# Will this change to a Trainium2 kernel pass its check?

The kernel runs 3 model parts in a row (unet, mamba780, pythia1b) on the 8 cores of one Trainium2 chip. It is written with Tile and Bass and kept as a source tree under src/, which a build step joins into one file. The check builds it, runs it in the instruction-level simulator with the race detector on, and compares the outputs with a reference. The source before the change passes.

## The change

~~~diff
--- a/src/pythia/attention.py
+++ b/src/pythia/attention.py
@@ -1,13 +1,12 @@
 from src.common.kernel import ACT, ALU, AXIS, BF
 from src.common.stream import RING, TURN, ring
-from src.pythia.config import HEAD, PAST, TOK
+from src.pythia.config import PAST, SCALE, TOK
 from src.pythia.plan import L_VP
 def scores(k, bank_t, bank):
-    s, pe, v, ap, dv = k.sb, k.pe, k.dve, k.sem("pa.pe"), k.sem("pa.dv")
-    qk = s["qk"]
-    v.wait_ge(k.sem("pq.dv"), 4)
-    v.tensor_tensor(s["prod"][:], qk[:, 0], qk[:, 1], ALU.mult).then_inc(dv, 1)
-    pe.wait_ge(k.sem("pq.dv"), 4)
+    s, pe, v, ap, dv, qk = k.sb, k.pe, k.dve, k.sem("pa.pe"), k.sem("pa.dv"), k.sb["qk"]
+    v.wait_ge(k.sem("pq.dv"), 3)
+    v.scalar_tensor_tensor(s["prod"][:], qk[:, 0], SCALE, qk[:, 1], ALU.mult, ALU.mult).then_inc(dv, 1)
+    pe.wait_ge(k.sem("pq.dv"), 3)
     pe.wait_ge(k.sem("pk.ac"), 6)
     for b in range(TOK):
         for m in range(2):
@@ -25,29 +24,39 @@
     v.wait_ge(ap, 2)
     v.tensor_reduce(mx[:, 0:1], bank[0:TOK, 0 : PAST + 1], AXIS.X, ALU.max, negate=True).then_inc(dv, 1)
     a.wait_ge(dv, 3)
-    a.activation(s["pe1"][:], bank[0:TOK, 0 : PAST + 1], ACT.Exp, bias=mx[:, 0:1], accum_out=mx[:, 1:2]).then_inc(k.sem("pa.ac"), 1)
+    a.activation(s["pe1"][:, 0 : PAST + 1], bank[0:TOK, 0 : PAST + 1], ACT.Exp, bias=mx[:, 0:1], accum_out=mx[:, 1:2]).then_inc(k.sem("pa.ac"), 1)
     v.wait_ge(k.sem("pa.ac"), 1)
     v.reciprocal(mx[:, 2:3], mx[:, 1:2]).then_inc(dv, 1)
     v.wait_ge(dv, 4)
-    v.tensor_scalar(s["pn"][:, 0 : PAST + 1], s["pe1"][:], mx[:, 2:3], None, ALU.mult).then_inc(dv, 1)
-    v.tensor_scalar(s["dg24"][:], s["eye"][0:TOK, 0:TOK], s["pe1"][:, PAST : PAST + 1], mx[:, 2:3], ALU.mult, ALU.mult).then_inc(dv, 1)
-def mix(k, bank_p, bank):
+    eye = s["eye"][0:TOK, 0:TOK]
+    v.tensor_scalar(s["dg2"][:, 0], eye, mx[:, 2:3], None, ALU.mult).then_inc(dv, 1)
+    v.scalar_tensor_tensor(s["dg2"][:, 1], eye, mx[:, 2:3], s["pe1"][:, PAST : PAST + 1].to_broadcast([TOK, TOK]), ALU.mult, ALU.mult).then_inc(dv, 1)
+def turn(k, bank_p, bank_d):
     s, pe, v, ap, dv = k.sb, k.pe, k.dve, k.sem("pa.pe"), k.sem("pa.dv")
-    pe.wait_ge(dv, 5)
-    pe.transpose(bank_p[:].bitcast(BF)[:, 0:TOK], s["pn"][:, 0:PAST], s["eye_bf"][0:TOK, 0:TOK]).then_inc(ap, 1)
+    pe.wait_ge(k.sem("pa.ac"), 1)
+    pe.transpose(bank_p[:].bitcast(BF)[:, 0:TOK], s["pe1"][:, 0:PAST], s["eye_bf"][0:TOK, 0:TOK]).then_inc(ap, 1)
     v.wait_ge(ap, 3)
     v.tensor_copy(s["pT"][:], bank_p[:].bitcast(BF)[:, 0:TOK]).then_inc(dv, 1)
     pe.wait_ge(dv, 6)
-    pe.wait_ge(k.sem("pq.ac"), 1)
-    for m in range(2):
-        pe.matmul(bank[:, TOK * m : TOK * m + TOK], s["vn"][:, 128 * m : 128 * m + 128], s["dg24"][:], start=(m == 0), stop=False, skip_group_check=True)
+    pe.matmul(bank_d[:, 0 : 2 * TOK], s["ones_f"][0:TOK, :], s["dg2"][:].rearrange("p i t -> p (i t)")).then_inc(ap, 1)
+    v.wait_ge(ap, 4)
+    v.tensor_copy(s["rp"][:].rearrange("p i t -> p (i t)"), bank_d[:, 0 : 2 * TOK]).then_inc(dv, 1)
+    v.wait_ge(dv, 8)
+    v.wait_ge(k.sem("pq.dv"), 4)
+    v.tensor_tensor(s["vT"][:], s["vT"][:], s["rp"][:, 1].unsqueeze(1).to_broadcast([128, 2, TOK]), ALU.mult).then_inc(dv, 1)
+def mix(k, bank):
+    s, pe, v, ap, dv = k.sb, k.pe, k.dve, k.sem("pa.pe"), k.sem("pa.dv")
     pe.wait_ge(dv, 7)
     pe.wait_ge(ring(k, L_VP), TURN * (L_VP // RING + 1))
     for m in range(2):
         for b in range(TOK):
             mm = pe.matmul(bank[:, TOK * m + b : TOK * m + b + 1], s["vp"][:, b, 128 * m : 128 * m + 128], s["pT"][:, b : b + 1],
-                           start=False, stop=(m * b == TOK - 1), skip_group_check=True)
+                           start=(m + b == 0), stop=(m * b == TOK - 1), skip_group_check=True)
     mm.then_inc(ap, 1)
-    v.wait_ge(ap, 4)
-    v.tensor_copy(s["mixT"][:].rearrange("p m t -> p (m t)"), bank[:, 0 : 2 * TOK]).then_inc(dv, 1)
+    v.wait_ge(ap, 5)
+    v.wait_ge(dv, 9)
+    src = bank[:, 0 : 2 * TOK].rearrange("p (m t) -> p m t", m=2)
+    v.tensor_tensor(s["prod"][:], src, s["rp"][:, 0].unsqueeze(1).to_broadcast([128, 2, TOK]), ALU.mult).then_inc(dv, 1)
+    v.wait_ge(dv, 10)
+    v.tensor_tensor(s["mixT"][:], s["prod"][:], s["vT"][:], ALU.add).then_inc(dv, 1)
 
--- a/src/pythia/config.py
+++ b/src/pythia/config.py
@@ -10,7 +10,7 @@
 SHARD |= {f"pythia1b_{x}": (EIGHT, None) for x in ("w_o", "w_down")}
 SHARD |= {f"pythia1b_{x}": (EIGHT,) for x in ("b_q", "b_k", "b_v", "b_o", "b_up", "b_down")}
 SHARD |= {f"pythia1b_{x}": (None, EIGHT, None, None) for x in ("k_past", "v_past")}
-ROWS = (("g_a", 16), ("b_a", 16), ("g_m", 16), ("b_m", 16), ("b_q", 2), ("b_k", 2), ("b_up", 8), ("b_o", 2), ("b_down", 2))
-G_A, B_A, G_M, B_M, B_Q, B_K, B_UP, B_O, B_DOWN, COS, SIN = 0, 16, 32, 48, 64, 66, 68, 76, 78, 80, 81
-NROWS = 82
+ROWS = (("g_a", 16), ("b_a", 16), ("g_m", 16), ("b_m", 16), ("b_q", 2), ("b_k", 2), ("b_up", 8), ("b_o", 2), ("b_down", 2), ("b_v", 2))
+G_A, B_A, G_M, B_M, B_Q, B_K, B_UP, B_O, B_DOWN, B_V, COS, SIN = 0, 16, 32, 48, 64, 66, 68, 76, 78, 80, 82, 83
+NROWS = 84
 
--- a/src/pythia/ffn.py
+++ b/src/pythia/ffn.py
@@ -2,15 +2,16 @@
 from src.common.stream import RING, TURN, ring
 from src.pythia.config import B_UP, CHUNKS, TOK, UP
 from src.pythia.plan import L_UP0, L_UP1
-def up(k, bank):
+def up(k, bank, blocks):
     s, pe = k.sb, k.pe
     pe.wait_ge(k.sem("pn.m"), 4)
     for load in (L_UP0, L_UP1):
         pe.wait_ge(ring(k, load), TURN * (load // RING + 1))
-    for j in range(UP):
+    for j in blocks:
         for ch in range(CHUNKS):
             mm = pe.matmul(bank[:, TOK * j : TOK * j + TOK], s["wup"][:, ch, 128 * j : 128 * j + 128], s["hm"][:, ch], start=(ch == 0), stop=(ch == 15))
-    mm.then_inc(k.sem("pf.pe"), 1)
+    if UP - 1 in blocks:
+        mm.then_inc(k.sem("pf.pe"), 1)
 def gelu(k, bank):
     s, v, a = k.sb, k.dve, k.act
     v.wait_ge(k.sem("pf.pe"), 1)
--- a/src/pythia/norm.py
+++ b/src/pythia/norm.py
@@ -1,10 +1,12 @@
 from src.common.kernel import ALU, BF
-from src.pythia.config import B_A, B_M, CHUNKS, EPS, G_A, G_M, OWN, TOK
+from src.pythia.config import CHUNKS, EPS, OWN, TOK
 def statistics(k):
     s, v, dv, st = k.sb, k.dve, k.sem("pn.dv"), k.sb["lnst"]
     v.wait_ge(k.sem("mo.r"), 32)
-    for i in range(4):
-        v.bn_stats(st[:, 6 * i : 6 * i + 6], s["xrow"][:, 512 * (i % 3) : 512 * (i % 3) + 512]).then_inc(dv, 1)
+    for i in range(3):
+        v.bn_stats(st[:, 6 * i : 6 * i + 6], s["xrow"][:, 512 * i : 512 * i + 512]).then_inc(dv, 1)
+    v.wait_ge(dv, 1)
+    v.tensor_copy(st[:, 18:24], st[:, 0:6]).then_inc(dv, 1)
     v.wait_ge(dv, 4)
     v.bn_aggr(s["lnmv"][:], st[:]).then_inc(dv, 1)
     v.wait_ge(dv, 5)
@@ -13,29 +15,26 @@
     k.pool.tensor_tensor(s["lnr"][:], s["lnr"][:], s["neghalf"][0:TOK, 0:1], ALU.pow).then_inc(k.sem("pn.pool"), 1)
     v.wait_ge(k.sem("pn.pool"), 1)
     v.tensor_scalar(s["xh"][:], s["xrow"][:], s["lnmv"][:, 0:1], s["lnr"][:, 0:1], ALU.subtract, ALU.mult).then_inc(dv, 1)
-def turn(k, bank_x, bank_h):
-    s, pe, a, tp, ac = k.sb, k.pe, k.act, k.sem("pn.pe"), k.sem("pn.ac")
-    eye = s["eye_bf"][0:TOK, 0:TOK]
-    for src, bank, sem, value in (("xrow", bank_x, "mo.r", 32), ("xh", bank_h, "pn.dv", 7)):
-        pe.wait_ge(k.sem(sem), value)
-        for ch in range(OWN):
-            mm = pe.transpose(bank[:].bitcast(BF)[:, TOK * ch : TOK * ch + TOK], s[src][:, 128 * ch : 128 * ch + 128], eye)
-        mm.then_inc(tp, 1)
-    bx, bh = (b[:].bitcast(BF)[:, 0 : TOK * OWN].rearrange("p (c t) -> p c t", t=TOK) for b in (bank_x, bank_h))
-    a.wait_ge(tp, 1)
-    a.copy(s["xT"][:, 0:OWN], bx).then_inc(ac, 1)
-    a.copy(s["xT"][:, OWN:CHUNKS], bx[:, 0 : CHUNKS - OWN]).then_inc(ac, 1)
-    a.wait_ge(tp, 2)
-    a.copy(s["xhT"][:], bh).then_inc(ac, 1)
-def affine(k):
-    s = k.sb
-    for eng, out, tmp, gain, bias, sem in ((k.dve, "ha", "pt1", G_A, B_A, "pn.h"), (k.pool, "hm", "pt2", G_M, B_M, "pn.m")):
-        h, t, done = s[out], s[tmp], k.sem(sem)
-        eng.wait_ge(k.sem("pn.ac"), 3)
-        for n, (a, b) in enumerate(((0, OWN), (OWN, CHUNKS))):
-            shape = [128, b - a, TOK]
-            g, c = (s["pcol"][:, x + a : x + b].unsqueeze(2).to_broadcast(shape) for x in (gain, bias))
-            eng.tensor_tensor(t[:, a:b], s["xhT"][:, 0 : b - a], g, ALU.mult).then_inc(done, 1)
-            eng.wait_ge(done, 2 * n + 1)
-            eng.tensor_tensor(h[:, a:b], t[:, a:b], c, ALU.add).then_inc(done, 1)
+def turn(k, src, bank, sem, value):
+    k.pe.wait_ge(k.sem(sem), value)
+    for ch in range(OWN):
+        mm = k.pe.transpose(bank[:].bitcast(BF)[:, TOK * ch : TOK * ch + TOK], k.sb[src][:, 128 * ch : 128 * ch + 128], k.sb["eye_bf"][0:TOK, 0:TOK])
+    mm.then_inc(k.sem("pn.pe"), 1)
+def chunks(bank):
+    return bank[:].bitcast(BF)[:, 0 : TOK * OWN].rearrange("p (c t) -> p c t", t=TOK)
+def affine(k, i, out, bank):
+    s, v, done = k.sb, k.dve, k.sem(("pn.h", "pn.m")[i])
+    x, t, h = chunks(bank), s["pt1"], s[out]
+    v.wait_ge(k.sem("pg.dv"), 4)
+    v.wait_ge(k.sem("pn.pe"), 1)
+    if i:
+        v.wait_ge(k.sem("pn.h"), 4)
+    for n, (a, b) in enumerate(((0, OWN), (OWN, CHUNKS))):
+        v.tensor_tensor(t[:, a:b], x[:, 0 : b - a], s["pgain"][:, 2 * i, a:b], ALU.mult).then_inc(done, 1)
+        v.wait_ge(done, 2 * n + 1)
+        v.tensor_tensor(h[:, a:b], t[:, a:b], s["pgain"][:, 2 * i + 1, a:b], ALU.add).then_inc(done, 1)
+def residual(k, bank):
+    k.act.wait_ge(k.sem("pn.pe"), 2)
+    k.act.copy(k.sb["xT"][:, 0:OWN], chunks(bank))
+    k.act.copy(k.sb["xT"][:, OWN:CHUNKS], chunks(bank)[:, 0 : CHUNKS - OWN]).then_inc(k.sem("pn.ac"), 1)
 
--- a/src/pythia/output.py
+++ b/src/pythia/output.py
@@ -9,19 +9,20 @@
 def partial(k, bank):
     s, pe = k.sb, k.pe
     pe.wait_ge(k.sem("po.dv"), 1)
-    pe.wait_ge(k.sem("pn.ac"), 2)
+    pe.wait_ge(k.sem("pn.ac"), 1)
     pe.matmul(bank[:, 0 : TOK * CHUNKS], s["eye8"][:], s["xT"][:].rearrange("p c t -> p (c t)"), start=True, stop=False, skip_group_check=True)
-    for load in (L_DN0, L_DN1, L_PO):
+    pe.wait_ge(ring(k, L_PO), TURN * (L_PO // RING + 1))
+    pe.wait_ge(k.sem("pa.dv"), 11)
+    for o in range(CHUNKS):
+        for m in range(2):
+            pe.matmul(bank[:, TOK * o : TOK * o + TOK], s["pwo"][:, m, 128 * o : 128 * o + 128], s["mixT"][:, m], start=False, stop=False, skip_group_check=True)
+    for load in (L_DN0, L_DN1):
         pe.wait_ge(ring(k, load), TURN * (load // RING + 1))
     pe.wait_ge(k.sem("pf.ac"), 1)
     for o in range(CHUNKS):
         for j in range(UP):
-            pe.matmul(bank[:, TOK * o : TOK * o + TOK], s["wdown"][:, j, 128 * o : 128 * o + 128], s["hid"][:, j], start=False, stop=False, skip_group_check=True)
-    pe.wait_ge(k.sem("pa.dv"), 8)
-    for o in range(CHUNKS):
-        for m in range(2):
-            mm = pe.matmul(bank[:, TOK * o : TOK * o + TOK], s["pwo"][:, m, 128 * o : 128 * o + 128], s["mixT"][:, m], start=False,
-                           stop=(m == 1), skip_group_check=True)
+            mm = pe.matmul(bank[:, TOK * o : TOK * o + TOK], s["wdown"][:, j, 128 * o : 128 * o + 128], s["hid"][:, j], start=False,
+                           stop=(j == UP - 1), skip_group_check=True)
     mm.then_inc(k.sem("po.pe"), 1)
 def send(k, bank):
     s, v, p, dv = k.sb, k.dve, k.pool, k.sem("po.dv")
--- a/src/pythia/plan.py
+++ b/src/pythia/plan.py
@@ -7,12 +7,12 @@
 PLAN += pack("MA", 0, [("kp", (P, TOK, HEAD), BF)])
 PLAN += pack("UW", 0, [("wup", (P, CHUNKS, 128 * UP), BF)])
 PLAN += [("wdown", (P, UP, 2048), BF, "MW", 0), ("pwo", (P, 2, 2048), BF, "MW", 32768)]
-PLAN += pack("SPARE", 4352, [("prow", (NROWS, 128), BF), ("bvrow", (1, HEAD), BF), ("pcol", (P, NROWS), F32), ("rot", (64, 64), BF)])
+PLAN += pack("SPARE", 4352, [("prow", (NROWS, 128), BF), ("pcol", (P, NROWS), F32), ("rot", (64, 64), BF)])
 PLAN += pack("UA", 2560, [("xrow", (TOK, 128 * OWN), BF)])
 PLAN += pack("UA", 6400, [
-    ("xh", (TOK, 128 * OWN), BF), ("xhT", (P, OWN, TOK), BF), ("xT", (P, CHUNKS, TOK), BF), ("ha", (P, CHUNKS, TOK), BF), ("hm", (P, CHUNKS, TOK), BF),
-    ("pt1", (P, CHUNKS, TOK), F32), ("pt2", (P, CHUNKS, TOK), F32), ("qk", (P, 2, 2, TOK), BF), ("prod", (P, 2, TOK), F32), ("vn", (TOK, HEAD), BF),
-    ("sS", (P, TOK), F32), ("pe1", (TOK, 129), F32), ("pn", (TOK, 130), BF), ("pT", (P, TOK), BF), ("dg24", (TOK, TOK), BF), ("mixT", (P, 2, TOK), BF),
+    ("xh", (TOK, 128 * OWN), BF), ("xT", (P, CHUNKS, TOK), BF), ("ha", (P, CHUNKS, TOK), BF), ("hm", (P, CHUNKS, TOK), BF), ("pgain", (P, 4, CHUNKS, TOK), BF),
+    ("pt1", (P, CHUNKS, TOK), BF), ("qk", (P, 2, 2, TOK), BF), ("vT", (P, 2, TOK), F32), ("prod", (P, 2, TOK), F32), ("sS", (P, TOK), F32),
+    ("pe1", (TOK, 130), BF), ("pT", (P, TOK), BF), ("dg2", (TOK, 2, TOK), F32), ("rp", (P, 2, TOK), F32), ("mixT", (P, 2, TOK), BF),
     ("upb", (P, UP, TOK), F32), ("hid", (P, UP, TOK), BF), ("eye8", (P, 128), BF)])
 PLAN += pack("MA", 7680, [("rv", (P, 8, 2 * TOK), F32), ("y2row", (TOK, 2048), BF), ("po", (P, CHUNKS, TOK), F32), ("ysl", (P, 2, TOK), F32),
                           ("y2s", (TOK, HEAD), BF), ("lnst", (TOK, 24), F32), ("lnmv", (TOK, 2), F32), ("lnr", (TOK, 1), F32), ("smx", (TOK, 4), F32)])
--- a/src/pythia/prep.py
+++ b/src/pythia/prep.py
@@ -1,8 +1,8 @@
-from src.common.kernel import ALU, BF
+from src.common.kernel import ACT, ALU, BF
 from src.common.stream import RING, TURN, ring
-from src.pythia.config import COS, NROWS, ROT, ROWS, SIN, TOK
+from src.pythia.config import CHUNKS, COS, NROWS, ROT, ROWS, SCALE, SIN, TOK
 from src.pythia.plan import L_KP
-NVEC = len(ROWS) + 5
+NVEC = len(ROWS) + 4
 def dmas(k):
     s, ld, ins = k.sb, k.sem("pp.ld"), k.ins
     at = 0
@@ -12,7 +12,6 @@
     for row, name in ((COS, "cos"), (SIN, "sin")):
         for half in (0, ROT):
             k.act.dma_start(out=s["prow"][row : row + 1, half : half + ROT], in_=ins[f"pythia1b_{name}"]).then_inc(ld, 16)
-    k.act.dma_start(out=s["bvrow"][:], in_=ins["pythia1b_b_v"].unsqueeze(0)).then_inc(ld, 16)
 def columns(k, bank):
     s, pe, v, dv = k.sb, k.pe, k.dve, k.sem("pp.dv")
     b, eye, rot = bank[:].bitcast(BF), s["eye"], s["rot"]
@@ -38,5 +37,9 @@
             mm = pe.transpose(bank[:, 128 * i : 128 * i + 128], s["kp"][:, b0 + i, 128 * m : 128 * m + 128], s["eye_bf"][:])
         mm.then_inc(kp, 1)
         a.wait_ge(kp, g + 1)
-        a.copy(s["kT"][:, m, b0 : b0 + 8].rearrange("p b s -> p (b s)"), bank).then_inc(ka, 1)
+        a.activation(s["kT"][:, m, b0 : b0 + 8].rearrange("p b s -> p (b s)"), bank, ACT.Copy, scale=SCALE).then_inc(ka, 1)
+def gains(k):
+    for i in range(4):
+        src = k.sb["pcol"][:, CHUNKS * i : CHUNKS * i + CHUNKS].unsqueeze(2).to_broadcast([128, CHUNKS, TOK])
+        k.dve.tensor_copy(k.sb["pgain"][:, i], src).then_inc(k.sem("pg.dv"), 1)
 
--- a/src/pythia/qkv.py
+++ b/src/pythia/qkv.py
@@ -1,36 +1,29 @@
 from src.common.kernel import ALU
 from src.common.stream import RING, TURN, ring
-from src.pythia.config import B_K, B_Q, CHUNKS, HEAD, ROT, SCALE, TOK
+from src.pythia.config import B_K, B_Q, B_V, CHUNKS, ROT, TOK
 from src.pythia.plan import L_K, L_Q, L_V
-def project(k, bank, bank_v):
-    s, pe, qp = k.sb, k.pe, k.sem("pq.pe")
+WEIGHTS = (("pwq", L_Q), ("pwk", L_K), ("pwv", L_V))
+def project(k, i, bank):
+    s, pe = k.sb, k.pe
+    w, load = WEIGHTS[i]
     pe.wait_ge(k.sem("pn.h"), 4)
-    for i, (w, load) in enumerate((("pwq", L_Q), ("pwk", L_K))):
-        pe.wait_ge(ring(k, load), TURN * (load // RING + 1))
-        for m in range(2):
-            at = TOK * (2 * i + m)
-            for ch in range(CHUNKS):
-                mm = pe.matmul(bank[i][:, TOK * m : TOK * m + TOK], s[w][:, ch, 128 * m : 128 * m + 128], s["ha"][:, ch], start=(ch == 0), stop=(ch == 15))
-        mm.then_inc(qp, 1)
-    pe.wait_ge(ring(k, L_V), TURN * (L_V // RING + 1))
-    for ch in range(CHUNKS):
-        pe.matmul(bank_v[0:TOK, 0:HEAD], s["ha"][:, ch], s["pwv"][:, ch], start=(ch == 0), stop=False)
-    pe.matmul(bank_v[0:TOK, 0:HEAD], s["ones_bf"][0:1, 0:TOK], s["bvrow"][:], start=False, stop=True).then_inc(qp, 1)
-def finish(k, bank, bank_v, bank_r):
-    s, v, pe, a, qp, dv = k.sb, k.dve, k.pe, k.act, k.sem("pq.pe"), k.sem("pq.dv")
+    pe.wait_ge(ring(k, load), TURN * (load // RING + 1))
+    for m in range(2):
+        for ch in range(CHUNKS):
+            mm = pe.matmul(bank[:, TOK * m : TOK * m + TOK], s[w][:, ch, 128 * m : 128 * m + 128], s["ha"][:, ch], start=(ch == 0), stop=(ch == 15))
+    mm.then_inc(k.sem("pq.pe"), 1)
+def finish(k, banks, bank_r):
+    s, v, pe, qp, dv = k.sb, k.dve, k.pe, k.sem("pq.pe"), k.sem("pq.dv")
     qk = s["qk"]
-    for i, col in enumerate((B_Q, B_K)):
+    def biased(out, i, col):
         v.wait_ge(qp, 1 + i)
         bias = s["pcol"][:, col : col + 2].unsqueeze(2).to_broadcast([128, 2, TOK])
-        src = bank[i][:, 0 : 2 * TOK].rearrange("p (m t) -> p m t", m=2)
-        v.tensor_tensor(qk[:, i], src, bias, ALU.add).then_inc(dv, 1)
-        if i == 0:
-            v.wait_ge(dv, 1)
-            v.tensor_scalar(qk[:, 0], qk[:, 0], SCALE, None, ALU.mult).then_inc(dv, 1)
-    pe.wait_ge(dv, 3)
+        return v.tensor_tensor(out, banks[i][:, 0 : 2 * TOK].rearrange("p (m t) -> p m t", m=2), bias, ALU.add)
+    biased(qk[:, 0], 0, B_Q).then_inc(dv, 1)
+    biased(qk[:, 1], 1, B_K).then_inc(dv, 1)
+    pe.wait_ge(dv, 2)
     pe.matmul(bank_r[0 : 2 * ROT, 0 : 2 * TOK], s["rot"][:], qk[0 : 2 * ROT, :, 0, :]).then_inc(qp, 1)
     v.wait_ge(qp, 4)
     v.tensor_copy(qk[0 : 2 * ROT, :, 0, :], bank_r[0 : 2 * ROT, 0 : 2 * TOK].rearrange("p (i t) -> p i t", i=2)).then_inc(dv, 1)
-    a.wait_ge(qp, 3)
-    a.copy(s["vn"][:], bank_v[0:TOK, 0:HEAD]).then_inc(k.sem("pq.ac"), 1)
+    biased(s["vT"][:], 2, B_V).then_inc(dv, 1)
 
--- a/src/schedule.py
+++ b/src/schedule.py
@@ -106,6 +106,7 @@
     k.pe.wait_ge(k.sem("mg.out"), 1)
     m_output.last24(k, b[4])
     m_output.hand_over(k)
+    p_prep.gains(k)
     gate.send(k)
     k.sp.wait_ge(k.sem("mo.r"), 32)
     stream.issue(k, pythia.L_DN1, weights[2:])
@@ -113,25 +114,31 @@
     on_rank0_wait(k, "un.rows", got)
 def pythia_layer(k, y1):
     b = k.ps
+    load_table(k, EXP)
     p_output.begin(k)
     p_norm.statistics(k)
-    p_norm.turn(k, b[0], b[3])
-    p_norm.affine(k)
-    p_qkv.project(k, (b[1], b[2]), b[6])
-    p_qkv.finish(k, (b[1], b[2]), b[6], b[0])
-    load_table(k, EXP)
-    p_attention.scores(k, b[3], b[5])
-    ffn.up(k, b[4])
+    p_norm.turn(k, "xh", b[3], "pn.dv", 7)
+    p_norm.affine(k, 0, "ha", b[3])
+    p_norm.affine(k, 1, "hm", b[3])
+    for i, bank in enumerate((b[1], b[2], b[6])):
+        p_qkv.project(k, i, bank)
+    p_qkv.finish(k, (b[1], b[2], b[6]), b[0])
+    p_attention.scores(k, b[4], b[5])
     p_attention.softmax(k, b[5])
+    ffn.up(k, b[7], range(0, 4))
+    p_attention.turn(k, b[0], b[3])
+    p_attention.mix(k, b[1])
+    ffn.up(k, b[7], range(4, 8))
     load_table(k, GELU)
-    ffn.gelu(k, b[4])
-    p_attention.mix(k, b[1], b[2])
-    p_output.partial(k, b[7])
+    ffn.gelu(k, b[7])
+    p_norm.turn(k, "xrow", b[4], "mo.r", 32)
+    p_norm.residual(k, b[4])
+    p_output.partial(k, b[6])
+    p_output.send(k, b[6])
     for c, bank in ((2, b[4]), (1, b[5]), (0, b[3])):
-        k.pe.wait_ge(k.sem("pf.dv"), 1)
+        k.pe.wait_ge(k.sem("pn.ac"), 1)
         m_output.project(k, c, bank)
     got = m_output.rows(k, y1)
-    p_output.send(k, b[7])
     on_rank0_wait(k, "mo.rows", got)
     k.sp.wait_ge(k.sem("mo.own"), 32)
 def store(k, i, rows):
~~~

## Review

Nothing has been printed yet beyond the change itself. Which files make up src/, so that the memory plan, the semaphores, the schedule and the streams can be located?

~~~text
$ wc -l src/*
    1 src/NAME
  206 src/build.py
   35 src/common/arena.py
   17 src/common/consts.py
   44 src/common/exchange.py
   46 src/common/groupnorm.py
   27 src/common/kernel.py
   11 src/common/stream.py
    3 src/common/tables.py
    9 src/main.py
   14 src/mamba/config.py
   23 src/mamba/conv.py
   59 src/mamba/decay.py
   48 src/mamba/gate.py
   34 src/mamba/norm.py
   75 src/mamba/output.py
   61 src/mamba/plan.py
   65 src/mamba/prep.py
   23 src/mamba/proj.py
   77 src/mamba/ssd.py
   52 src/pythia/attention.py
   15 src/pythia/config.py
   20 src/pythia/ffn.py
   40 src/pythia/norm.py
   47 src/pythia/output.py
   38 src/pythia/plan.py
   41 src/pythia/prep.py
   35 src/pythia/qkv.py
  161 src/schedule.py
  143 src/unet/attention.py
   11 src/unet/config.py
   78 src/unet/conv.py
   76 src/unet/load.py
   42 src/unet/output.py
   75 src/unet/plan.py
   68 src/unet/qkv.py
 1820 total
~~~

The listing gave the file names and lengths, with the order of a layer in src/schedule.py of 161 lines. In what order does the schedule call the parts of pythia_layer and of the layer before it, and on which banks?

~~~text
$ cat -n src/schedule.py | sed -n '82,161p'
82	    m_output.residual24(k, b[0])
83	    m_output.residual(k, b[3])
84	    weights = pythia.last(k)
85	    ssd.values(k)
86	    proj.gate(k, b[2], 0, "mc.ac", 2)
87	    k.sp.wait_ge(k.sem("mo.xp"), 1)
88	    k.sp.wait_ge(k.sem("mj.pe"), 9)
89	    stream.issue(k, pythia.L_PO, weights[0:2])
90	    gate.silu(k, 2, b[6])
91	    ssd.states(k, b[7], b[0])
92	    for i, bank in ((1, b[1]), (0, b[2])):
93	        gate.silu(k, i, bank)
94	    ssd.inside(k, 2, b[4])
95	    ssd.carried(k, 2, b[7])
96	    gate.gate(k, 2, b[4])
97	    ssd.inside(k, 1, b[5])
98	    ssd.carried_pe(k, 1, b[0])
99	    ssd.inside(k, 0, b[3])
100	    gate.turn(k, 2, b[6])
101	    ssd.carried_dve(k, 1, b[0])
102	    gate.send24(k)
103	    for c, bank, out in ((1, b[5], b[1]), (0, b[3], b[2])):
104	        gate.gate(k, c, bank)
105	        gate.turn(k, c, out)
106	    k.pe.wait_ge(k.sem("mg.out"), 1)
107	    m_output.last24(k, b[4])
108	    m_output.hand_over(k)
109	    gate.send(k)
110	    k.sp.wait_ge(k.sem("mo.r"), 32)
111	    stream.issue(k, pythia.L_DN1, weights[2:])
112	    k.sp.wait_ge(k.sem("un.own"), 16)
113	    on_rank0_wait(k, "un.rows", got)
114	def pythia_layer(k, y1):
115	    b = k.ps
116	    p_output.begin(k)
117	    p_norm.statistics(k)
118	    p_norm.turn(k, b[0], b[3])
119	    p_norm.affine(k)
120	    p_qkv.project(k, (b[1], b[2]), b[6])
121	    p_qkv.finish(k, (b[1], b[2]), b[6], b[0])
122	    load_table(k, EXP)
123	    p_attention.scores(k, b[3], b[5])
124	    ffn.up(k, b[4])
125	    p_attention.softmax(k, b[5])
126	    load_table(k, GELU)
127	    ffn.gelu(k, b[4])
128	    p_attention.mix(k, b[1], b[2])
129	    p_output.partial(k, b[7])
130	    for c, bank in ((2, b[4]), (1, b[5]), (0, b[3])):
131	        k.pe.wait_ge(k.sem("pf.dv"), 1)
132	        m_output.project(k, c, bank)
133	    got = m_output.rows(k, y1)
134	    p_output.send(k, b[7])
135	    on_rank0_wait(k, "mo.rows", got)
136	    k.sp.wait_ge(k.sem("mo.own"), 32)
137	def store(k, i, rows):
138	    with k.tc.If(k.nc.sync.partition_id() == 0):
139	        k.nc.sync.dma_start(out=k.outs[i], in_=rows[:, :])
140	def run(k):
141	    arena.place(k, unet.PLAN)
142	    arena.place(k, mamba.PLAN)
143	    arena.place(k, pythia.PLAN)
144	    arena.banks(k)
145	    y0 = k.nc.dram_tensor("y0_rows", [512, 1280], BF)
146	    y1 = k.nc.dram_tensor("y1_rows", [384, 1536], BF)
147	    with arena.section(k, "unet"):
148	        unet_layer(k)
149	    with arena.section(k, "mamba", [y0]):
150	        mamba_layer(k, y0)
151	    store(k, 0, y0)
152	    with arena.section(k, "pythia", [y1]):
153	        pythia_layer(k, y1)
154	    store(k, 1, y1)
155	    with arena.section(k, "rows"):
156	        p_output.reduce(k, k.ps[6])
157	        k.pool.wait_ge(k.sem("po.y"), 16)
158	        k.pool.wait_ge(k.sem("agl"), PIECES * 5)
159	        k.pool.wait_ge(k.sem("mg.l"), 16 * 8)
160	        sends_done(k, 3)
161	    k.nc.sync.dma_start(out=k.outs[2], in_=k.sb["y2row"][:])
~~~

The listing gave src/pythia/plan.py as 38 lines. Which regions and offsets hold the pythia tensors, and which tensors share the packs that the change edits?

~~~text
$ cat -n src/pythia/plan.py | sed -n '1,38p'
1	from src.common.arena import pack
2	from src.common.kernel import BF, F32, P
3	from src.mamba.plan import EARLY, LOADS as MAMBA_LOADS
4	from src.pythia.config import CHUNKS, HEAD, NROWS, OWN, TOK, UP
5	PLAN = pack("PK", 0, [("kT", (P, 2, TOK, 128), BF), ("pwq", (P, CHUNKS, HEAD), BF), ("pwk", (P, CHUNKS, HEAD), BF), ("pwv", (P, CHUNKS, HEAD), BF),
6	                      ("vp", (P, TOK, HEAD), BF)])
7	PLAN += pack("MA", 0, [("kp", (P, TOK, HEAD), BF)])
8	PLAN += pack("UW", 0, [("wup", (P, CHUNKS, 128 * UP), BF)])
9	PLAN += [("wdown", (P, UP, 2048), BF, "MW", 0), ("pwo", (P, 2, 2048), BF, "MW", 32768)]
10	PLAN += pack("SPARE", 4352, [("prow", (NROWS, 128), BF), ("bvrow", (1, HEAD), BF), ("pcol", (P, NROWS), F32), ("rot", (64, 64), BF)])
11	PLAN += pack("UA", 2560, [("xrow", (TOK, 128 * OWN), BF)])
12	PLAN += pack("UA", 6400, [
13	    ("xh", (TOK, 128 * OWN), BF), ("xhT", (P, OWN, TOK), BF), ("xT", (P, CHUNKS, TOK), BF), ("ha", (P, CHUNKS, TOK), BF), ("hm", (P, CHUNKS, TOK), BF),
14	    ("pt1", (P, CHUNKS, TOK), F32), ("pt2", (P, CHUNKS, TOK), F32), ("qk", (P, 2, 2, TOK), BF), ("prod", (P, 2, TOK), F32), ("vn", (TOK, HEAD), BF),
15	    ("sS", (P, TOK), F32), ("pe1", (TOK, 129), F32), ("pn", (TOK, 130), BF), ("pT", (P, TOK), BF), ("dg24", (TOK, TOK), BF), ("mixT", (P, 2, TOK), BF),
16	    ("upb", (P, UP, TOK), F32), ("hid", (P, UP, TOK), BF), ("eye8", (P, 128), BF)])
17	PLAN += pack("MA", 7680, [("rv", (P, 8, 2 * TOK), F32), ("y2row", (TOK, 2048), BF), ("po", (P, CHUNKS, TOK), F32), ("ysl", (P, 2, TOK), F32),
18	                          ("y2s", (TOK, HEAD), BF), ("lnst", (TOK, 24), F32), ("lnmv", (TOK, 2), F32), ("lnr", (TOK, 1), F32), ("smx", (TOK, 4), F32)])
19	L_KP = EARLY
20	L_Q, L_K, L_V, L_VP, L_UP0, L_UP1, L_PO, L_DN0, L_DN1 = range(MAMBA_LOADS, MAMBA_LOADS + 9)
21	def _thirds(dst, src, cuts):
22	    return [(dst[:, a:b], src[:, a:b]) for a, b in zip(cuts, cuts[1:])]
23	def _rows(x):
24	    return x.rearrange("(k p) n -> p k n", p=128)
25	def early(k):
26	    past = k.ins["pythia1b_k_past"].rearrange("b o s e -> s (b o) e")
27	    return [_thirds(k.sb["kp"], past, (0, 8, 16, 24))]
28	def resident(k):
29	    out = [_thirds(k.sb[f"pw{x}"], _rows(k.ins[f"pythia1b_w_{x}"]), (0, 6, 11, 16)) for x in "qkv"]
30	    return out + [_thirds(k.sb["vp"], k.ins["pythia1b_v_past"].rearrange("b o s e -> s (b o) e"), (0, 8, 16, 24))]
31	def up(k, half):
32	    cuts = (0, 3, 6, 8) if half == 0 else (8, 11, 14, 16)
33	    return [_thirds(k.sb["wup"], _rows(k.ins["pythia1b_w_up"]), cuts)]
34	def last(k):
35	    o, dn = _rows(k.ins["pythia1b_w_o"]), _rows(k.ins["pythia1b_w_down"])
36	    w = k.sb["pwo"]
37	    out = [[(w[:, 0], o[:, 0]), (w[:, 1, 0:1024], o[:, 1, 0:1024]), (w[:, 1, 1024:2048], o[:, 1, 1024:2048])]]
38	    return out + [_thirds(k.sb["wdown"], dn, cuts) for cuts in ((0, 2, 3, 4), (4, 6, 7, 8))]
~~~

The listing gave src/common/arena.py as 35 lines. How are regions sized, and does pack check for overlap or overflow of the bytes it places?

~~~text
$ cat -n src/common/arena.py | sed -n '1,35p'
1	from contextlib import contextmanager
2	from src.common.kernel import BF, F32, P
3	BASE, END = 16512, 229344
4	SIZES = dict(CONST=8192, UW=33280, UG=23040, UA=19968, MO=9216, PK=49152, MA=27648, MW=28928, YT=7680, SPARE=5600)
5	START, _at = {}, BASE
6	for _name, _size in SIZES.items():
7	    START[_name] = _at
8	    _at += _size
9	assert _at <= END, _at
10	def pack(region, byte, tensors):
11	    rows = []
12	    for name, shape, dtype in tensors:
13	        size = 2 if dtype == BF else 4
14	        for n in shape[1:]:
15	            size *= n
16	        rows.append((name, shape, dtype, region, byte))
17	        byte += (size + 31) // 32 * 32
18	    assert byte <= SIZES[region], (region, name, byte)
19	    return rows
20	def place(k, plan):
21	    for name, shape, dtype, region, byte in plan:
22	        k.sb[name] = k.nc.alloc_sbuf_tensor_at(name, list(shape), dtype, offset=START[region] + byte)
23	def banks(k):
24	    for i in range(8):
25	        k.ps[i] = k.nc.alloc_psum_tensor(f"bank{i}", [P, 512], F32)
26	@contextmanager
27	def section(k, name, dram=()):
28	    k.sb.touched, k.ps.touched, done = frozenset(), frozenset(), {}
29	    with k.tc.tile_critical(name=name, done=done):
30	        yield
31	        fins = {k.sem(f"{name}.{e}"): eng for e, eng in (("pe", k.pe), ("act", k.act), ("dve", k.dve), ("pool", k.pool), ("sp", k.sp))}
32	        tiles = [t[:] for t in (*(k.sb[n] for n in sorted(k.sb.touched)), *(k.ps[i] for i in sorted(k.ps.touched)), *dram)]
33	        for fin, eng in fins.items():
34	            eng.nop().then_inc(fin, 1)
35	            done[(fin, 1)] = tiles
~~~

The schedule puts p_prep.gains inside mamba_layer after m_output.hand_over and before gate.send; pgain lies in UA, placed by raw offset with no overlap check in arena.pack. Which mamba tensors lie in UA at the bytes of pgain?

~~~text
$ cat -n src/mamba/plan.py | sed -n '1,61p'
1	from concourse import bass
2	from src.common.arena import pack
3	from src.common.kernel import BF, F32, P
4	from src.mamba.config import BC, CHUNKS, DT, EXTRA, MINE, OUT, OUT_A, OUT_B, U, WIDTH, Z
5	from src.unet.plan import LOADS as UNET_LOADS
6	KC = CHUNKS + EXTRA
7	PLAN = pack("CONST", 4096, [("tri", (P, 128), F32), ("ones_f", (P, 128), F32), ("mask4", (P, 512), BF), ("mask_f", (P, 512), F32)])
8	PLAN += pack("MW", 0, [("win", (P, KC, WIDTH), BF)])
9	PLAN += pack("CONST", 1632, [("tri_bf", (P, 128), BF), ("dah", (P, 18), BF), ("dal", (P, 18), BF)])
10	PLAN += pack("MO", 0, [("wom", (P, 24, OUT), BF)])
11	PLAN += pack("UG", 0, [("G", (P, 24, 384), BF)])
12	PLAN += pack("UA", 6400, [
13	    ("E", (P, 18, 128), BF), ("vald", (P, 3, MINE), BF), ("vald2", (P, 2, MINE), BF), ("S1", (P, MINE), BF), ("S2", (P, MINE), BF),
14	    ("ysum", (P, 2, MINE), F32)])
15	PLAN += pack("UA", 19456, [("wcol", (P, 10), BF), ("sel", (P, 4, OUT_B), BF)])
16	PLAN += pack("UG", 18432, [
17	    ("link", (P, 384), BF), ("put2", (P, 2, 128), BF), ("y1a", (P, 3, OUT_A), BF), ("y1b", (P, 3, OUT_B), BF), ("xb", (P, 3, OUT_B), BF),
18	    ("G24", (P, 24, 24), BF), ("ssg24", (24, 8), F32), ("y24", (24, OUT), BF), ("x24", (24, OUT), BF)])
19	PLAN += pack("MA", 0, [("sq", (P, CHUNKS, 384), BF)])
20	PLAN += pack("MA", 0, [("sz", (P, 3, MINE), BF), ("mg", (P, 3, MINE), BF), ("gT", (P, 3, 384), BF), ("gT24", (P, 3, 24), BF), ("sqj", (P, MINE), BF)])
21	PLAN += pack("MA", 7680, [("Rb", (P, 384), F32), ("uS", (P, 5, 392), BF), ("valT", (P, 3, 384), BF), ("putT", (P, 384), BF), ("getT", (P, 384), BF)])
22	PLAN += pack("MA", 16992, [
23	    ("dg", (P, 20, 128), BF), ("dskip", (P, 3, 128), BF), ("mvrow", (17, 128), BF), ("trow", (4, 640), BF), ("brow3", (1, 18), BF),
24	    ("gcol", (P, 17), F32), ("tapc", (P, 20), F32), ("b18", (P, 18), F32), ("skc", (P, 3), F32), ("rst", (P, 3), F32),
25	    ("dx", (P, 18), F32), ("dl", (P, 18), F32), ("dt", (P, 18), F32), ("da", (P, 18), F32), ("na", (P, 6), F32), ("nrl", (P, 18), F32),
26	    ("tot", (P, 18), F32), ("er", (P, 18), F32), ("de", (P, 18), F32), ("et", (P, 18), F32), ("ssq", (P, 3), F32),
27	    ("ssg", (P, 8, 3), F32), ("rs", (P, 3), F32), ("rs24", (24, 1), F32), ("selx", (P, 4, OUT_B), F32)])
28	EARLY = UNET_LOADS
29	FIRST = EARLY + 1
30	L_Z, L_ZX, L_U, L_UX, L_BC, L_BCX, L_DT, L_DTX, L_O = range(FIRST, FIRST + 9)
31	LOADS = FIRST + 9
32	def _rows(dst, src):
33	    by = src.rearrange("(r q) n -> r q n", q=160)
34	    return [(dst[:, 0:8], src.rearrange("(r q) n -> q r n", q=160)[0:128])] + [(dst[:, 8 + h], by[:, 128 + h : 160 : 2]) for h in range(2)]
35	def _extra(dst, src):
36	    last = src[1408:1440].rearrange("(c h) n -> c h n", h=2)
37	    return [(dst[:, 10], src[1280:1408]), (dst[0:96, 11], src[1440:1536]), (dst[0:16, 12:14], last)]
38	def loads(k):
39	    win, w = k.sb["win"], {x: k.ins[f"mamba780_w_{x}"] for x in ("z", "u", "dt")}
40	    mine = w["u"][:, bass.ds(k.rank(k.sp) * MINE, MINE)]
41	    out = []
42	    for at, n, src in ((Z, MINE, w["z"]), (U, MINE, mine), (BC, 256, w["u"][:, 3072:3328]), (DT, 6, w["dt"])):
43	        out += [_rows(win[:, :, at : at + n], src[0:1280]), _extra(win[:, :, at : at + n], src)]
44	    return out
45	def output_loads(k):
46	    w, rank = k.sb["wom"], k.rank(k.sp)
47	    by = k.ins["mamba780_w_o"].rearrange("(k p) n -> p k n", p=128)
48	    a, b = by[:, :, bass.ds(rank * OUT_A, OUT_A)], by[:, :, bass.ds(rank * OUT_B + 1280, OUT_B)]
49	    return [[(w[:, 0:12, 0:OUT_A], a[:, 0:12]), (w[:, 12:24, 0:OUT_A], a[:, 12:24]), (w[:, :, OUT_A:OUT], b)]]
50	def vectors(k):
51	    s, ins = k.sb, {x: k.ins[f"mamba780_{x}"] for x in ("g_a", "taps", "dt_bias", "a_log", "skip", "g_o")}
52	    g, r = ins["g_a"], s["mvrow"]
53	    by = g[0:1280].rearrange("(r q) -> r q", q=160)
54	    out = [(r[0:8, :], by[:, 0:128], False)]
55	    out += [(r[8 + h : 9 + h, :].rearrange("o (r c) -> o r c", r=8), by[:, 128 + h : 160 : 2].unsqueeze(0), True) for h in range(2)]
56	    out += [(r[10:11, :], g[1280:1408].unsqueeze(0), False), (r[11:12, 0:96], g[1440:1536].unsqueeze(0), False)]
57	    out += [(r[12 + h : 13 + h, 0:16], g[1408 + h : 1440 : 2].unsqueeze(0), True) for h in range(2)]
58	    out += [(r[14:17, :], ins["g_o"].rearrange("(m p) -> m p", p=128), False)]
59	    mine = ins["taps"][:, bass.ds(k.rank(k.act) * MINE, MINE)]
60	    out += [(s["trow"][:, 0:384], mine, False), (s["trow"][:, 384:640], ins["taps"][:, 3072:3328], False)]
61	    return out + [(s["brow3"][:, 6 * i : 6 * i + 6], ins[x].unsqueeze(0), False) for i, x in enumerate(("dt_bias", "a_log", "skip"))]
~~~

The pythia plan gives NROWS, OWN and TOK by name only. What are their values, together with SCALE and ROT, so that the offsets in UA can be added up?

~~~text
$ cat -n src/pythia/config.py | sed -n '1,15p'
1	TOK, CH, PAST, HEAD, FF = 24, 2048, 128, 256, 8192
2	CHUNKS = CH // 128
3	OWN = 12
4	UP = FF // 8 // 128
5	ROT = 32
6	EPS = 1e-5
7	SCALE = 0.0625
8	EIGHT = ("core_a", "core_b", "hbm")
9	SHARD = {f"pythia1b_{x}": (None, EIGHT) for x in ("w_q", "w_k", "w_v", "w_up")}
10	SHARD |= {f"pythia1b_{x}": (EIGHT, None) for x in ("w_o", "w_down")}
11	SHARD |= {f"pythia1b_{x}": (EIGHT,) for x in ("b_q", "b_k", "b_v", "b_o", "b_up", "b_down")}
12	SHARD |= {f"pythia1b_{x}": (None, EIGHT, None, None) for x in ("k_past", "v_past")}
13	ROWS = (("g_a", 16), ("b_a", 16), ("g_m", 16), ("b_m", 16), ("b_q", 2), ("b_k", 2), ("b_up", 8), ("b_o", 2), ("b_down", 2))
14	G_A, B_A, G_M, B_M, B_Q, B_K, B_UP, B_O, B_DOWN, COS, SIN = 0, 16, 32, 48, 64, 66, 68, 76, 78, 80, 81
15	NROWS = 82
~~~

The change moves send, and begin sits at the head of pythia_layer. What do begin, send and reduce do, and which semaphores do they raise and wait on?

~~~text
$ cat -n src/pythia/output.py | sed -n '1,47p'
1	from src.common.kernel import ALU, AXIS
2	from src.common.stream import RING, TURN, ring
3	from src.pythia.config import B_DOWN, B_O, CHUNKS, HEAD, TOK, UP
4	from src.pythia.plan import L_DN0, L_DN1, L_PO
5	def begin(k):
6	    k.dve.tensor_scalar(k.sb["eye8"][:], k.sb["eye"][:], 0.125, None, ALU.mult).then_inc(k.sem("po.dv"), 1)
7	    b = k.sb["pcol"]
8	    k.dve.tensor_tensor(b[:, B_O : B_O + 2], b[:, B_O : B_O + 2], b[:, B_DOWN : B_DOWN + 2], ALU.add).then_inc(k.sem("po.dv"), 1)
9	def partial(k, bank):
10	    s, pe = k.sb, k.pe
11	    pe.wait_ge(k.sem("po.dv"), 1)
12	    pe.wait_ge(k.sem("pn.ac"), 2)
13	    pe.matmul(bank[:, 0 : TOK * CHUNKS], s["eye8"][:], s["xT"][:].rearrange("p c t -> p (c t)"), start=True, stop=False, skip_group_check=True)
14	    for load in (L_DN0, L_DN1, L_PO):
15	        pe.wait_ge(ring(k, load), TURN * (load // RING + 1))
16	    pe.wait_ge(k.sem("pf.ac"), 1)
17	    for o in range(CHUNKS):
18	        for j in range(UP):
19	            pe.matmul(bank[:, TOK * o : TOK * o + TOK], s["wdown"][:, j, 128 * o : 128 * o + 128], s["hid"][:, j], start=False, stop=False, skip_group_check=True)
20	    pe.wait_ge(k.sem("pa.dv"), 8)
21	    for o in range(CHUNKS):
22	        for m in range(2):
23	            mm = pe.matmul(bank[:, TOK * o : TOK * o + TOK], s["pwo"][:, m, 128 * o : 128 * o + 128], s["mixT"][:, m], start=False,
24	                           stop=(m == 1), skip_group_check=True)
25	    mm.then_inc(k.sem("po.pe"), 1)
26	def send(k, bank):
27	    s, v, p, dv = k.sb, k.dve, k.pool, k.sem("po.dv")
28	    v.wait_ge(k.sem("po.pe"), 1)
29	    v.tensor_copy(s["po"][:].rearrange("p c t -> p (c t)"), bank[:, 0 : TOK * CHUNKS]).then_inc(dv, 1)
30	    p.wait_ge(dv, 3)
31	    p.remote_dma_broadcast_einops(s["rv"][:], s["po"][:].rearrange("p c t -> p (c t)"), remote_sem=k.sem("po.r"), local_sem=k.sem("mg.l"),
32	                                  rearrange="R p (S f) -> S p R f")
33	def reduce(k, bank_y):
34	    s, pe, v, p, dv = k.sb, k.pe, k.dve, k.pool, k.sem("po.dv")
35	    v.wait_ge(k.sem("po.r"), 16)
36	    v.tensor_reduce(s["ysl"][:].rearrange("p m t -> p (m t)"), s["rv"][:].rearrange("p r f -> p f r"), AXIS.X, ALU.add).then_inc(dv, 1)
37	    v.wait_ge(dv, 4)
38	    bias = s["pcol"][:, B_O : B_O + 2].unsqueeze(2).to_broadcast([128, 2, TOK])
39	    v.tensor_tensor(s["ysl"][:], s["ysl"][:], bias, ALU.add).then_inc(dv, 1)
40	    pe.wait_ge(dv, 5)
41	    for m in range(2):
42	        mm = pe.transpose(bank_y[0:TOK, 128 * m : 128 * m + 128], s["ysl"][:, m], s["eye"][:])
43	    mm.then_inc(k.sem("po.pe"), 1)
44	    v.wait_ge(k.sem("po.pe"), 2)
45	    v.tensor_copy(s["y2s"][:], bank_y[0:TOK, 0:HEAD]).then_inc(dv, 1)
46	    p.wait_ge(dv, 6)
47	    p.remote_dma_broadcast_einops(s["y2row"][:], s["y2s"][:], remote_sem=k.sem("po.y"), local_sem=k.sem("mg.l"), repeat="R p c -> S p (R c)")
~~~

The schedule calls hand_over and last24 before gains and m_output.project on banks 3, 4 and 5 inside pythia_layer. What do these wait for, and what do they write in SBUF and PSUM?

~~~text
$ cat -n src/mamba/output.py | sed -n '1,75p'
1	from src.common.exchange import to_rank0
2	from src.common.kernel import ALU, AXIS, BF
3	from src.common.stream import RING, TURN, ring
4	from src.mamba.config import EPS, INNER, OUT, OUT_A, OUT_B
5	from src.mamba.plan import L_O
6	PICK = (0, 1, 8, 9)
7	def residual(k, bank):
8	    s, pe = k.sb, k.pe
9	    for c in range(3):
10	        for i, ch in enumerate(PICK):
11	            mm = pe.matmul(bank[:, OUT_B * c : OUT_B * c + OUT_B], s["yT"][:, ch, 128 * c : 128 * c + 128], s["sel"][:, i], start=(i == 0), stop=(i == 3))
12	    mm.then_inc(k.sem("mo.xp"), 1)
13	    k.dve.wait_ge(k.sem("mo.xp"), 1)
14	    k.dve.tensor_copy(s["xb"][:].rearrange("p c n -> p (c n)"), bank[:, 0 : 3 * OUT_B]).then_inc(k.sem("mo.x"), 1)
15	def residual24(k, bank):
16	    s, pe, b, eye = k.sb, k.pe, bank[:].bitcast(BF), k.sb["eye_bf"]
17	    pe.transpose(b[0:24, 0:128], s["x0"][:, 360:384], eye[:])
18	    pe.transpose(b[0:24, 128:160], s["x1"][64:96, 104:128], eye[64:96, 64:96])
19	    for i, ch in enumerate(PICK):
20	        mm = pe.matmul(bank[0:24, 128 : 128 + OUT_B], s["yT"][:, ch, 360:384], s["sel"][:, i], start=(i == 0), stop=(i == 3))
21	    mm.then_inc(k.sem("mo.pe24"), 1)
22	    v = k.dve
23	    v.wait_ge(k.sem("mo.pe24"), 1)
24	    v.tensor_copy(s["x24"][:, 0:OUT_A], b[0:24, 0:OUT_A])
25	    v.tensor_copy(s["x24"][:, OUT_A:OUT], bank[0:24, 128 : 128 + OUT_B]).then_inc(k.sem("mo.dv24"), 1)
26	def scale(k, out, sums, dv, value, pool):
27	    v = k.dve
28	    v.tensor_reduce(out, sums, AXIS.X, ALU.add).then_inc(dv, 1)
29	    v.wait_ge(dv, value - 1)
30	    v.tensor_scalar(out, out, 1.0 / INNER, EPS, ALU.mult, ALU.add).then_inc(dv, 1)
31	    k.pool.wait_ge(dv, value)
32	    k.pool.tensor_tensor(out, out, k.sb["neghalf"][0 : out.shape[0], 0:1], ALU.pow).then_inc(pool, 1)
33	def last24(k, bank):
34	    s, pe, v = k.sb, k.pe, k.dve
35	    pe.wait_ge(ring(k, L_O), TURN * (L_O // RING + 1))
36	    pe.wait_ge(k.sem("mg.r24"), 32)
37	    for kk in range(24):
38	        mm = pe.matmul(bank[0:24, 0:OUT], s["G24"][:, kk], s["wom"][:, kk], start=(kk == 0), stop=(kk == 23))
39	    mm.then_inc(k.sem("mo.pe24"), 1)
40	    v.wait_ge(k.sem("mg.r24"), 32)
41	    scale(k, s["rs24"][:], s["ssg24"][:], k.sem("mo.dv24"), 3, k.sem("mo.pool24"))
42	    v.wait_ge(k.sem("mo.pool24"), 1)
43	    v.wait_ge(k.sem("mo.pe24"), 2)
44	    v.scalar_tensor_tensor(s["y24"][:], bank[0:24, 0:OUT], s["rs24"][:], s["x24"][:], ALU.mult, ALU.add).then_inc(k.sem("mo.dv24"), 1)
45	def hand_over(k):
46	    p, x, y = k.pool, k.sb["xrow"], k.sb["y24"]
47	    p.wait_ge(k.sem("mo.dv24"), 4)
48	    how = dict(remote_sem=k.sem("mo.r"), local_sem=k.sem("mg.l"), repeat="R p c -> S p (R c)")
49	    p.remote_dma_broadcast_einops(x[:, 0 : 8 * OUT_A], y[:, 0:OUT_A], **how)
50	    p.remote_dma_broadcast_einops(x[:, 8 * OUT_A :], y[:, OUT_A:OUT], **how)
51	def project(k, c, bank):
52	    s, pe, v, n = k.sb, k.pe, k.dve, 3 - c
53	    pe.wait_ge(k.sem("mg.r"), 32)
54	    for kk in range(24):
55	        mm = pe.matmul(bank[:, 0:OUT], s["G"][:, kk, 128 * c : 128 * c + 128], s["wom"][:, kk], start=(kk == 0), stop=(kk == 23))
56	    mm.then_inc(k.sem("mo.pe"), 1)
57	    v.wait_ge(k.sem("mg.r"), 32)
58	    rs = s["rs"][:, c : c + 1]
59	    scale(k, rs, s["ssg"][:, :, c], k.sem("mo.dv"), 2 * n, k.sem("mo.pool"))
60	    v.wait_ge(k.sem("mo.x"), 1)
61	    v.wait_ge(k.sem("mo.pool"), n)
62	    v.wait_ge(k.sem("mo.pe"), n)
63	    v.scalar_tensor_tensor(s["y1a"][:, c], bank[:, 0:OUT_A], rs, s["xt"][:, c], ALU.mult, ALU.add)
64	    v.scalar_tensor_tensor(s["y1b"][:, c], bank[:, OUT_A:OUT], rs, s["xb"][:, c], ALU.mult, ALU.add).then_inc(k.sem("mo.y"), 1)
65	def rows(k, dram):
66	    a, b = k.sb["y1a"][:], k.sb["y1b"][:]
67	    out = dram.rearrange("(i p) c -> p i c", p=128)
68	    first = 8 * OUT_A
69	    def moves(r):
70	        return [(out[:, :, OUT_A * r : OUT_A * r + OUT_A], a), (out[:, :, first + OUT_B * r : first + OUT_B * r + OUT_B], b)]
71	    k.pool.wait_ge(k.sem("mo.y"), 3)
72	    k.sp.wait_ge(k.sem("mo.y"), 3)
73	    for dst, src in moves(0):
74	        k.sp.dma_start(out=dst, in_=src).then_inc(k.sem("mo.own"), 16)
75	    return to_rank0(k, moves, "mo.rows")
~~~

The mamba plan puts E, vald, vald2, S1, S2 and ysum in UA from byte 6400, and the new plan puts pgain there from 11776 by the sum of its terms 6400, 3072, 768, 768 and 768. Which engines write and read vald and vald2 in the ssd part, and behind what waits?

~~~text
$ cat -n src/mamba/ssd.py | sed -n '1,77p'
1	from src.common.kernel import ALU, BF
2	from src.mamba.config import HEAD, HEADS, MINE
3	def heads(ap):
4	    return ap.rearrange("p (h e) -> p h e", h=HEADS)
5	def over(col, c, n):
6	    return col[:, HEADS * c : HEADS * c + HEADS].unsqueeze(2).to_broadcast([128, HEADS, n])
7	def link(k, bank):
8	    s, pe, a, v = k.sb, k.pe, k.act, k.dve
9	    pe.wait_ge(k.sem("mc.ac"), 2)
10	    for c in range(3):
11	        t = slice(128 * c, 128 * c + 128)
12	        mm = pe.matmul(bank[:, t], s["putT"][:, t], s["getT"][:, t])
13	    mm.then_inc(k.sem("ms.pe"), 1)
14	    a.wait_ge(k.sem("ms.pe"), 1)
15	    a.copy(s["link"][:], bank[:, 0:384]).then_inc(k.sem("ms.ac"), 1)
16	    v.wait_ge(k.sem("ms.ac"), 1)
17	    for c in range(3):
18	        v.wait_ge(k.sem("mf.ac"), 6 * c + 6)
19	        e = s["E"][:, 6 * c : 6 * c + 6]
20	        v.tensor_tensor(e, e, s["link"][:, 128 * c : 128 * c + 128].unsqueeze(1).to_broadcast([128, HEADS, 128]), ALU.mult).then_inc(k.sem("ms.dv"), 1)
21	def turn(k):
22	    s, pe, sp = k.sb, k.pe, k.sem("ms.pe")
23	    b4, b5, eye = k.ps[4][:].bitcast(BF), k.ps[5][:].bitcast(BF), s["eye_bf"]
24	    pe.wait_ge(k.sem("mc.ac"), 5)
25	    for c in range(3):
26	        for m in range(3):
27	            dst = (b4[:, 512 * c : 512 * c + 384] if c < 2 else b5[:, 0:384])[:, 128 * m : 128 * m + 128]
28	            mm = pe.transpose(dst, s["valT"][:, m, 128 * c : 128 * c + 128], eye[:])
29	        if c == 1:
30	            mm.then_inc(sp, 1)
31	    for c in range(2):
32	        mm = pe.transpose(b5[:, 512 + 128 * c : 640 + 128 * c], s["putT"][:, 128 * c : 128 * c + 128], eye[:])
33	    mm.then_inc(sp, 1)
34	def values(k):
35	    s, v, a, sp, dv = k.sb, k.dve, k.act, k.sem("ms.pe"), k.sem("ms.dv")
36	    b4, b5 = k.ps[4][:].bitcast(BF), k.ps[5][:].bitcast(BF)
37	    a.wait_ge(sp, 3)
38	    a.copy(s["put2"][:].rearrange("p c n -> p (c n)"), b5[:, 512:768]).then_inc(k.sem("ms.ac"), 1)
39	    v.wait_ge(sp, 2)
40	    for c in range(2):
41	        v.tensor_tensor(heads(s["vald"][:, c]), heads(b4[:, 512 * c : 512 * c + 384]), over(s["dt"], c, HEAD), ALU.mult).then_inc(dv, 1)
42	    v.wait_ge(k.sem("md.ac"), 7)
43	    for c in range(2):
44	        v.wait_ge(dv, 4 + c)
45	        v.tensor_tensor(heads(s["vald2"][:, c]), heads(s["vald"][:, c]), over(s["de"], c, HEAD), ALU.mult).then_inc(dv, 1)
46	    v.wait_ge(k.sem("ms.ac"), 2)
47	    v.tensor_tensor(heads(s["vald"][:, 2]), heads(b5[:, 0:384]), over(s["dt"], 2, HEAD), ALU.mult).then_inc(dv, 1)
48	def states(k, bank1, bank2):
49	    s, pe, v, sp, dv = k.sb, k.pe, k.dve, k.sem("ms.pe"), k.sem("ms.dv")
50	    pe.wait_ge(dv, 7)
51	    pe.wait_ge(k.sem("ms.ac"), 2)
52	    for c, bank in enumerate((bank1, bank2)):
53	        pe.matmul(bank[:, 0:MINE], s["put2"][:, c], s["vald2"][:, c]).then_inc(sp, 1)
54	    v.wait_ge(sp, 4)
55	    v.tensor_copy(s["S1"][:], bank1[:, 0:MINE]).then_inc(dv, 1)
56	    v.tensor_tensor(heads(s["Rb"][:]), heads(bank1[:, 0:MINE]), over(s["et"], 1, HEAD), ALU.mult).then_inc(dv, 1)
57	    v.wait_ge(sp, 5)
58	    v.wait_ge(dv, 10)
59	    v.tensor_tensor(s["S2"][:], s["Rb"][:], bank2[:, 0:MINE], ALU.add).then_inc(dv, 1)
60	def inside(k, c, bank):
61	    s, pe = k.sb, k.pe
62	    pe.wait_ge(k.sem("ms.dv"), 8)
63	    for m in range(3):
64	        pe.matmul(bank[:, 128 * m : 128 * m + 128], s["valT"][:, m, 128 * c : 128 * c + 128], s["dskip"][:, m], start=(m == 0), stop=False, skip_group_check=True)
65	    for h in range(HEADS):
66	        mm = pe.matmul(bank[:, HEAD * h : HEAD * h + HEAD], s["E"][:, 6 * c + h], s["vald"][:, c, HEAD * h : HEAD * h + HEAD],
67	                       start=False, stop=(h == HEADS - 1), skip_group_check=True)
68	    mm.then_inc(k.sem("ms.pe"), 1)
69	def carried_pe(k, c, bank):
70	    k.pe.wait_ge(k.sem("ms.dv"), 11)
71	    k.pe.matmul(bank[:, 0:MINE], k.sb["getT"][:, 128 * c : 128 * c + 128], k.sb["S2" if c == 2 else "S1"][:]).then_inc(k.sem("ms.pe"), 1)
72	def carried_dve(k, c, bank):
73	    k.dve.wait_ge(k.sem("ms.pe"), 11 - 2 * c)
74	    k.dve.tensor_tensor(heads(k.sb["ysum"][:, c - 1]), heads(bank[:, 0:MINE]), over(k.sb["er"], c, HEAD), ALU.mult).then_inc(k.sem("ms.dv"), 1)
75	def carried(k, c, bank):
76	    carried_pe(k, c, bank)
77	    carried_dve(k, c, bank)
~~~

The bytes of pgain fall where vald and vald2 are placed if MINE is 384. The mamba layer calls gate.gate, gate.turn, send24 and send around hand_over and gains. What do they leave running on the DVE, the PE and the Pool, and which tensors do they touch?

~~~text
$ cat -n src/mamba/gate.py | sed -n '1,48p'
1	from src.common.kernel import ACT, ALU, BF
2	from src.mamba.config import MINE
3	def silu(k, c, bank):
4	    k.act.wait_ge(k.sem("mj.pe"), 9 - c)
5	    k.act.activation(k.sb["sz"][:, c], bank[:, 0:MINE], ACT.Silu, scale=k.sb["rst"][:, c : c + 1]).then_inc(k.sem("mg.ac"), 1)
6	def gate(k, c, bank):
7	    s, v, a = k.sb, k.dve, k.act
8	    v.wait_ge(k.sem("ms.pe"), 10 - 2 * c)
9	    v.wait_ge(k.sem("mg.ac"), 3 - c)
10	    y = bank[:, 0:MINE]
11	    if c:
12	        v.wait_ge(k.sem("ms.dv"), 14 - c)
13	        v.tensor_tensor(s["ysum"][:, c - 1], y, s["ysum"][:, c - 1], ALU.add).then_inc(k.sem("mg.dv"), 1)
14	        v.wait_ge(k.sem("mg.dv"), 3 - c)
15	        y = s["ysum"][:, c - 1]
16	    v.tensor_tensor(s["mg"][:, c], y, s["sz"][:, c], ALU.mult).then_inc(k.sem("mg.out"), 1)
17	    a.wait_ge(k.sem("mg.out"), 3 - c)
18	    if c < 2:
19	        a.wait_ge(k.sem("mg.sq"), 2 - c)
20	    a.activation(s["sqj"][:], s["mg"][:, c], ACT.Square, accum_out=s["ssq"][:, c : c + 1]).then_inc(k.sem("mg.sq"), 1)
21	def turn(k, c, bank):
22	    s, pe, v, n = k.sb, k.pe, k.dve, 3 - c
23	    b = bank[:].bitcast(BF)
24	    pe.wait_ge(k.sem("mg.out"), n)
25	    for m in range(3):
26	        mm = pe.transpose(b[:, 128 * m : 128 * m + 128], s["mg"][:, c, 128 * m : 128 * m + 128], s["eye_bf"][:])
27	    mm.then_inc(k.sem("mg.pe"), 1)
28	    v.wait_ge(k.sem("mg.pe"), n)
29	    src = b[:, 0:384].rearrange("p (m t) -> p m t", m=3)
30	    gain = s["gcol"][:, 14:17].unsqueeze(2)
31	    if c == 2:
32	        v.tensor_tensor(s["gT24"][:], src[:, :, 104:128], gain.to_broadcast([128, 3, 24]), ALU.mult).then_inc(k.sem("mg.t"), 1)
33	    v.tensor_tensor(s["gT"][:, :, 128 * c : 128 * c + 128], src, gain.to_broadcast([128, 3, 128]), ALU.mult).then_inc(k.sem("mg.t"), 1)
34	def send24(k):
35	    s, p = k.sb, k.pool
36	    how = dict(remote_sem=k.sem("mg.r24"), local_sem=k.sem("mg.l"))
37	    p.wait_ge(k.sem("mg.sq"), 1)
38	    p.remote_dma_broadcast_einops(s["ssg24"][:].unsqueeze(2), s["ssq"][104:128, 2:3], repeat="R p i -> S p R i", **how)
39	    p.wait_ge(k.sem("mg.t"), 1)
40	    dst = s["G24"][:].rearrange("p (r m) t -> p r (m t)", r=8)
41	    p.remote_dma_broadcast_einops(dst, s["gT24"][:].rearrange("p m t -> p (m t)"), repeat="R p f -> S p R f", **how)
42	def send(k):
43	    s, p = k.sb, k.pool
44	    how = dict(remote_sem=k.sem("mg.r"), local_sem=k.sem("mg.l"))
45	    p.wait_ge(k.sem("mg.t"), 4)
46	    p.wait_ge(k.sem("mg.sq"), 3)
47	    p.remote_dma_broadcast_einops(s["ssg"][:], s["ssq"][:], repeat="R p i -> S p R i", **how)
48	    p.remote_dma_broadcast_einops(s["G"][:], s["gT"][:], repeat="R p m t -> S p (R m) t", **how)
~~~

The change alters the softmax and mix, and the diff shows parts of it. How do scores and softmax look in full before the change, with the semaphores pa.dv, pa.pe and pa.ac that they raise?

~~~text
$ cat -n src/pythia/attention.py | sed -n '1,52p'
1	from src.common.kernel import ACT, ALU, AXIS, BF
2	from src.common.stream import RING, TURN, ring
3	from src.pythia.config import HEAD, PAST, TOK
4	from src.pythia.plan import L_VP
5	def scores(k, bank_t, bank):
6	    s, pe, v, ap, dv = k.sb, k.pe, k.dve, k.sem("pa.pe"), k.sem("pa.dv")
7	    qk = s["qk"]
8	    v.wait_ge(k.sem("pq.dv"), 4)
9	    v.tensor_tensor(s["prod"][:], qk[:, 0], qk[:, 1], ALU.mult).then_inc(dv, 1)
10	    pe.wait_ge(k.sem("pq.dv"), 4)
11	    pe.wait_ge(k.sem("pk.ac"), 6)
12	    for b in range(TOK):
13	        for m in range(2):
14	            mm = pe.matmul(bank_t[:, b : b + 1], s["kT"][:, m, b], qk[:, 0, m, b : b + 1], start=(b + m == 0), stop=(b == TOK - 1 and m == 1), skip_group_check=True)
15	    mm.then_inc(ap, 1)
16	    v.wait_ge(ap, 1)
17	    v.tensor_copy(s["sS"][:], bank_t[:, 0:TOK]).then_inc(dv, 1)
18	    pe.wait_ge(dv, 1)
19	    for m in range(2):
20	        pe.matmul(bank[0:TOK, PAST : PAST + 1], s["prod"][:, m], s["ones_f"][:, 0:1], start=(m == 0), stop=(m == 1))
21	    pe.wait_ge(dv, 2)
22	    pe.transpose(bank[0:TOK, 0:PAST], s["sS"][:], s["eye"][:]).then_inc(ap, 1)
23	def softmax(k, bank):
24	    s, v, a, ap, dv, mx = k.sb, k.dve, k.act, k.sem("pa.pe"), k.sem("pa.dv"), k.sb["smx"]
25	    v.wait_ge(ap, 2)
26	    v.tensor_reduce(mx[:, 0:1], bank[0:TOK, 0 : PAST + 1], AXIS.X, ALU.max, negate=True).then_inc(dv, 1)
27	    a.wait_ge(dv, 3)
28	    a.activation(s["pe1"][:], bank[0:TOK, 0 : PAST + 1], ACT.Exp, bias=mx[:, 0:1], accum_out=mx[:, 1:2]).then_inc(k.sem("pa.ac"), 1)
29	    v.wait_ge(k.sem("pa.ac"), 1)
30	    v.reciprocal(mx[:, 2:3], mx[:, 1:2]).then_inc(dv, 1)
31	    v.wait_ge(dv, 4)
32	    v.tensor_scalar(s["pn"][:, 0 : PAST + 1], s["pe1"][:], mx[:, 2:3], None, ALU.mult).then_inc(dv, 1)
33	    v.tensor_scalar(s["dg24"][:], s["eye"][0:TOK, 0:TOK], s["pe1"][:, PAST : PAST + 1], mx[:, 2:3], ALU.mult, ALU.mult).then_inc(dv, 1)
34	def mix(k, bank_p, bank):
35	    s, pe, v, ap, dv = k.sb, k.pe, k.dve, k.sem("pa.pe"), k.sem("pa.dv")
36	    pe.wait_ge(dv, 5)
37	    pe.transpose(bank_p[:].bitcast(BF)[:, 0:TOK], s["pn"][:, 0:PAST], s["eye_bf"][0:TOK, 0:TOK]).then_inc(ap, 1)
38	    v.wait_ge(ap, 3)
39	    v.tensor_copy(s["pT"][:], bank_p[:].bitcast(BF)[:, 0:TOK]).then_inc(dv, 1)
40	    pe.wait_ge(dv, 6)
41	    pe.wait_ge(k.sem("pq.ac"), 1)
42	    for m in range(2):
43	        pe.matmul(bank[:, TOK * m : TOK * m + TOK], s["vn"][:, 128 * m : 128 * m + 128], s["dg24"][:], start=(m == 0), stop=False, skip_group_check=True)
44	    pe.wait_ge(dv, 7)
45	    pe.wait_ge(ring(k, L_VP), TURN * (L_VP // RING + 1))
46	    for m in range(2):
47	        for b in range(TOK):
48	            mm = pe.matmul(bank[:, TOK * m + b : TOK * m + b + 1], s["vp"][:, b, 128 * m : 128 * m + 128], s["pT"][:, b : b + 1],
49	                           start=False, stop=(m * b == TOK - 1), skip_group_check=True)
50	    mm.then_inc(ap, 1)
51	    v.wait_ge(ap, 4)
52	    v.tensor_copy(s["mixT"][:].rearrange("p m t -> p (m t)"), bank[:, 0 : 2 * TOK]).then_inc(dv, 1)
~~~

Vald and vald2 are read by PE at ssd.py 53 and 66, and gate.py 8 makes the DVE wait for those matmuls before gains, so pgain is ordered there. Open: rv at MA 7680 beside sqj at the end of a pack from MA 0, whose remote write loses the mg.r wait of m_output.project. Who touches sqj, Rb and rv, and what is HEADS?

~~~text
$ grep -rnE '"sqj"|"Rb"|"rv"|HEADS, HEAD|HEADS =|"mg\.sq"|"mg\.r"|"mo\.r"|"mo\.dv24"' src
src/mamba/norm.py:34:    k.dve.tensor_copy(s["Rb"][:], bank[:, 0:384]).then_inc(k.sem("mn.dv"), 1)
src/mamba/config.py:2:HEADS, HEAD = 6, 64
src/mamba/output.py:25:    v.tensor_copy(s["x24"][:, OUT_A:OUT], bank[0:24, 128 : 128 + OUT_B]).then_inc(k.sem("mo.dv24"), 1)
src/mamba/output.py:41:    scale(k, s["rs24"][:], s["ssg24"][:], k.sem("mo.dv24"), 3, k.sem("mo.pool24"))
src/mamba/output.py:44:    v.scalar_tensor_tensor(s["y24"][:], bank[0:24, 0:OUT], s["rs24"][:], s["x24"][:], ALU.mult, ALU.add).then_inc(k.sem("mo.dv24"), 1)
src/mamba/output.py:47:    p.wait_ge(k.sem("mo.dv24"), 4)
src/mamba/output.py:48:    how = dict(remote_sem=k.sem("mo.r"), local_sem=k.sem("mg.l"), repeat="R p c -> S p (R c)")
src/mamba/output.py:53:    pe.wait_ge(k.sem("mg.r"), 32)
src/mamba/output.py:57:    v.wait_ge(k.sem("mg.r"), 32)
src/mamba/gate.py:19:        a.wait_ge(k.sem("mg.sq"), 2 - c)
src/mamba/gate.py:20:    a.activation(s["sqj"][:], s["mg"][:, c], ACT.Square, accum_out=s["ssq"][:, c : c + 1]).then_inc(k.sem("mg.sq"), 1)
src/mamba/gate.py:37:    p.wait_ge(k.sem("mg.sq"), 1)
src/mamba/gate.py:44:    how = dict(remote_sem=k.sem("mg.r"), local_sem=k.sem("mg.l"))
src/mamba/gate.py:46:    p.wait_ge(k.sem("mg.sq"), 3)
src/mamba/plan.py:20:PLAN += pack("MA", 0, [("sz", (P, 3, MINE), BF), ("mg", (P, 3, MINE), BF), ("gT", (P, 3, 384), BF), ("gT24", (P, 3, 24), BF), ("sqj", (P, MINE), BF)])
src/mamba/plan.py:21:PLAN += pack("MA", 7680, [("Rb", (P, 384), F32), ("uS", (P, 5, 392), BF), ("valT", (P, 3, 384), BF), ("putT", (P, 384), BF), ("getT", (P, 384), BF)])
src/mamba/conv.py:11:    v.tensor_tensor(k.sb["uS"][:, x, LEFT : LEFT + 384], k.ps[1 + x][:, 0:384], k.sb["Rb"][:], ALU.mult).then_inc(k.sem("mc.dv"), 1)
src/mamba/ssd.py:56:    v.tensor_tensor(heads(s["Rb"][:]), heads(bank1[:, 0:MINE]), over(s["et"], 1, HEAD), ALU.mult).then_inc(dv, 1)
src/mamba/ssd.py:59:    v.tensor_tensor(s["S2"][:], s["Rb"][:], bank2[:, 0:MINE], ALU.add).then_inc(dv, 1)
src/pythia/norm.py:5:    v.wait_ge(k.sem("mo.r"), 32)
src/pythia/norm.py:19:    for src, bank, sem, value in (("xrow", bank_x, "mo.r", 32), ("xh", bank_h, "pn.dv", 7)):
src/pythia/output.py:31:    p.remote_dma_broadcast_einops(s["rv"][:], s["po"][:].rearrange("p c t -> p (c t)"), remote_sem=k.sem("po.r"), local_sem=k.sem("mg.l"),
src/pythia/output.py:36:    v.tensor_reduce(s["ysl"][:].rearrange("p m t -> p (m t)"), s["rv"][:].rearrange("p r f -> p f r"), AXIS.X, ALU.add).then_inc(dv, 1)
src/pythia/plan.py:17:PLAN += pack("MA", 7680, [("rv", (P, 8, 2 * TOK), F32), ("y2row", (TOK, 2048), BF), ("po", (P, CHUNKS, TOK), F32), ("ysl", (P, 2, TOK), F32),
src/schedule.py:110:    k.sp.wait_ge(k.sem("mo.r"), 32)
src/unet/config.py:1:POS, CH, HEADS, HEAD = 512, 1280, 20, 64
~~~

norm.py, conv.py and ssd.py touch Rb on the DVE; sqj is written by ACT at gate.py 20, and with HEADS 6 and HEAD 64 it ends at 7840, inside rv. PE and DVE wait for mg.r in output.py 53 and 57, which send used to follow. The missing order of rv behind a peer's Square on sqj rests on printed lines. Does the changed kernel stop with a data race on those bytes?

## Verdict

1. The change moves p_output.send ahead of m_output.project. Both put waits on DVE.
2. Placement: sqj lies in MA at 3*2304 + 160 = 7072 and ends at 7072 + 768 = 7840 (mamba/plan.py 20). rv starts at 7680 (pythia/plan.py 17), and its row 0 is 48*4 = 192 bytes. They share 7680 to 7840.
3. ACT writes sqj three times (gate.py 20). Before, send followed DVE's wait for mg.r 32 (output.py 57), and gate.send raises mg.r behind mg.sq 3 (gate.py 46): each peer's Squares came first.
4. Now the sender waits for po.pe, reached through mo.r. A peer's hand_over waits for mo.dv24 4, a DVE count. last24 needs mg.r24, and send24 waits for mg.sq 1. Nothing orders a peer's second and third Squares before the remote write into its rv.
5. pgain (11776 to 14848) overlaps vald and vald2. gate.py 8 and output.py 43 put DVE behind their PE readers: closed. Banks: b[3] is first reused in p_attention.turn behind pa.dv 6, b[4] in p_norm.turn of xrow after PE's wait for pa.dv 7 in mix, b[6] in partial behind pn.ac 1, b[0] behind pa.ac 1: closed. Counts of pa.dv (11), pa.pe (5), pq.dv (4) fit.
6. The missing order weighs most: data race likely.

Forecast: data race.

## The check

~~~text
tile_stack_unet_mamba780_pythia1b.py: 34 modules, 1662 lines
E   concourse.bass_interp.WorkerRaceCondition: Worker process crashed during simulation: 2 (exit code 1), 3 (exit code 1), 4 (exit code 1), 5 (exit code 1), 6 (exit code 1), 7 (exit code 1), 8 (exit code 1)
E   Worker 2 raised bass_rust.RaceCondition: Multi-core race on timed_kernel/rv_238: prior op issued by core 1, current op issued by core 0 (detected on core 1)
E   WRITE(timed_kernel/rv_238) without proper synchronization with prior op WRITE(timed_kernel/sqj_176) which is core 1 Activation instruction #125, but this WRITE is only synchronized with core 1 Activation instructions through #123.
E   Prior Instruction I-2331 : ACT Activation wait:S[mg_sq]>=2 out=[dt.bfloat16@timed_kernel/sqj_176_set:[[384, 128], [1, 384]], dt.float32@timed_kernel/ssq_202_set:[[3, 128], [1, 1]]] in=[dt.bfloat16@timed_kernel/mg_173_set:[[1152, 128], [1, 384]], 0, 1, 0] func=ActivationFunctionType.Square  update:S[mg_sq]++1 layer=timed_kernel
E   Current Instruction I-3284 :  PL RemoteDMABroadcastHostgenTriggerAnt wait:S[po_dv]>=3 out=[dt.float32@timed_kernel/rv_238_set:[[384, 128], [1, 384]]] in=[dt.float32@timed_kernel/po_240_set:[[384, 128], [1, 384]]] contiguous_bytes=192 remote_sem=214 remote_sem_name=po_r local_sem_update=SyncUpdate(sync_type='semaphore', id=188, ant_name='mg_l', update_mode='sem-add-imm', update_value=16, update_reg=None) src_stride_d=192 src_stride_i=262144 src_stride_j=0 dst_stride_s=192 dst_stride_i=262144 dst_stride_j=0 dim_i=128 dim_j=1 dst_shared=False cce=0 cce_dtype=0 replica_group_size=8 port_peer_only=False  layer=timed_kernel
E   Prior WRITE AP: PhysicalAccessPattern(ap=[[384, 128], [1, 384]], offset=0, dtype=dt.bfloat16, dynamic_ap_info=None, memref='timed_kernel/sqj_176', memsetref='timed_kernel/sqj_176_set', shape_register=None, bass_ap=None)
E   Current WRITE AP: PhysicalAccessPattern(ap=[[384, 128], [1, 48]], offset=0, dtype=dt.float32, dynamic_ap_info=None, memref='timed_kernel/rv_238', memsetref='timed_kernel/rv_238_set', shape_register=None, bass_ap=None)
E   Shadow view of prior WRITE:1699
E   Shadow view of current WRITE:2604
E   Prior Instruction Traceback:
E     File "test_sim_stack_unet_mamba780_pythia1b.py", line 1161, in test_tile_stack_unet_mamba780_pythia1b
E       _rtest()
E     File "test_sim_stack_unet_mamba780_pythia1b.py", line 867, in test_tile_stack_unet_mamba780_pythia1b
E       _ret = tile_stack_unet_mamba780_pythia1b_kernel(tc, ins, outs)
E     File "src/main.py:9, in tile_stack_unet_mamba780_pythia1b_kernel
E       schedule__run(common_kernel__Kernel(tc, ins, outs))
E     File "src/schedule.py:157, in schedule__run
E       schedule__mamba_layer(k, y0)
E     File "src/schedule.py:104, in schedule__mamba_layer
E       mamba_gate__gate(k, c, bank)
E     File "src/mamba/gate.py:20, in mamba_gate__gate
E       a.activation(s["sqj"][:], s["mg"][:, c], common_kernel__ACT.Square, accum_out=s["ssq"][:, c : c + 1]).then_inc(k.sem("mg.sq"), 1)
E   Current Instruction Traceback:
E     File "test_sim_stack_unet_mamba780_pythia1b.py", line 1161, in test_tile_stack_unet_mamba780_pythia1b
E       _rtest()
E     File "test_sim_stack_unet_mamba780_pythia1b.py", line 867, in test_tile_stack_unet_mamba780_pythia1b
E       _ret = tile_stack_unet_mamba780_pythia1b_kernel(tc, ins, outs)
E     File "src/main.py:9, in tile_stack_unet_mamba780_pythia1b_kernel
E       schedule__run(common_kernel__Kernel(tc, ins, outs))
E     File "src/schedule.py:160, in schedule__run
E       schedule__pythia_layer(k, y1)
E     File "src/schedule.py:137, in schedule__pythia_layer
E       pythia_output__send(k, b[6])
E     File "src/pythia/output.py:32, in pythia_output__send
E       p.remote_dma_broadcast_einops(s["rv"][:], s["po"][:].rearrange("p c t -> p (c t)"), remote_sem=k.sem("po.r"), local_sem=k.sem("mg.l"),
E     File "concourse/bass.py", line 830, in remote_dma_broadcast_einops
E   (The other workers' errors are in this exception's `raised`, and on stderr.)
1 failed
~~~

## Finding the cause

The run answered that it is a data race: the Pool's write of rv from core 0 meets ACT's Square on sqj of core 1. How does send stand in the changed output.py, and which line there comes just before the broadcast?

~~~text
$ cat -n src/pythia/output.py | sed -n '26,48p'
26	    mm.then_inc(k.sem("po.pe"), 1)
27	def send(k, bank):
28	    s, v, p, dv = k.sb, k.dve, k.pool, k.sem("po.dv")
29	    v.wait_ge(k.sem("po.pe"), 1)
30	    v.tensor_copy(s["po"][:].rearrange("p c t -> p (c t)"), bank[:, 0 : TOK * CHUNKS]).then_inc(dv, 1)
31	    p.wait_ge(dv, 3)
32	    p.remote_dma_broadcast_einops(s["rv"][:], s["po"][:].rearrange("p c t -> p (c t)"), remote_sem=k.sem("po.r"), local_sem=k.sem("mg.l"),
33	                                  rearrange="R p (S f) -> S p R f")
34	def reduce(k, bank_y):
35	    s, pe, v, p, dv = k.sb, k.pe, k.dve, k.pool, k.sem("po.dv")
36	    v.wait_ge(k.sem("po.r"), 16)
37	    v.tensor_reduce(s["ysl"][:].rearrange("p m t -> p (m t)"), s["rv"][:].rearrange("p r f -> p f r"), AXIS.X, ALU.add).then_inc(dv, 1)
38	    v.wait_ge(dv, 4)
39	    bias = s["pcol"][:, B_O : B_O + 2].unsqueeze(2).to_broadcast([128, 2, TOK])
40	    v.tensor_tensor(s["ysl"][:], s["ysl"][:], bias, ALU.add).then_inc(dv, 1)
41	    pe.wait_ge(dv, 5)
42	    for m in range(2):
43	        mm = pe.transpose(bank_y[0:TOK, 128 * m : 128 * m + 128], s["ysl"][:, m], s["eye"][:])
44	    mm.then_inc(k.sem("po.pe"), 1)
45	    v.wait_ge(k.sem("po.pe"), 2)
46	    v.tensor_copy(s["y2s"][:], bank_y[0:TOK, 0:HEAD]).then_inc(dv, 1)
47	    p.wait_ge(dv, 6)
48	    p.remote_dma_broadcast_einops(s["y2row"][:], s["y2s"][:], remote_sem=k.sem("po.y"), local_sem=k.sem("mg.l"), repeat="R p c -> S p (R c)")
~~~

The message names instructions of ACT on core 1 as ordered through 123 while Square is 125. Does check.log name any tensor other than rv from the other workers?

~~~text
$ grep -rnE 'Multi-core race|without proper|Worker [0-9]+ raised|RaceCondition' check.log
31:bass_rust.RaceCondition: Multi-core race on timed_kernel/rv_238: prior op issued by core 7, current op issued by core 0 (detected on core 7)
91:bass_rust.RaceCondition: Multi-core race on timed_kernel/rv_238: prior op issued by core 2, current op issued by core 0 (detected on core 2)
151:bass_rust.RaceCondition: Multi-core race on timed_kernel/rv_238: prior op issued by core 3, current op issued by core 0 (detected on core 3)
211:bass_rust.RaceCondition: Multi-core race on timed_kernel/rv_238: prior op issued by core 5, current op issued by core 0 (detected on core 5)
271:bass_rust.RaceCondition: Multi-core race on timed_kernel/rv_238: prior op issued by core 6, current op issued by core 0 (detected on core 6)
331:bass_rust.RaceCondition: Multi-core race on timed_kernel/rv_238: prior op issued by core 4, current op issued by core 0 (detected on core 4)
391:bass_rust.RaceCondition: Multi-core race on timed_kernel/rv_238: prior op issued by core 1, current op issued by core 0 (detected on core 1)
449:E   concourse.bass_interp.WorkerRaceCondition: Worker process crashed during simulation: 2 (exit code 1), 3 (exit code 1), 4 (exit code 1), 5 (exit code 1), 6 (exit code 1), 7 (exit code 1), 8 (exit code 1)
450:E   Worker 2 raised bass_rust.RaceCondition: Multi-core race on timed_kernel/rv_238: prior op issued by core 1, current op issued by core 0 (detected on core 1)
451:E   WRITE(timed_kernel/rv_238) without proper synchronization with prior op WRITE(timed_kernel/sqj_176) which is core 1 Activation instruction #125, but this WRITE is only synchronized with core 1 Activation instructions through #123.
~~~

check.log answered that each reported race, for cores 1 to 7, is on rv with the current op issued by core 0. Does a Pool wait for mg.r ahead of the broadcast in p_output.send make the kernel pass?

The message names core 0's remote write of rv (pythia/output.py 32) and a peer's Square writing sqj (mamba/gate.py 20). sqj runs from MA byte 7072 to 7840 and rv begins at 7680, so the 192 bytes of rv's row 0 meet sqj's last 160. In the source before the change, send followed m_output.project, whose DVE waits for mg.r 32 (mamba/output.py 57); gate.send raises mg.r behind mg.sq 3 (gate.py 46), after the peers' Squares. The change moves p_output.send ahead of m_output.project in schedule.py. What orders it then is mo.r, whose chain through mg.r24 and send24 covers mg.sq 1 only (gate.py 37). The check agrees: ordered through ACT 123, the race at 125.

~~~diff
--- a/src/pythia/output.py
+++ b/src/pythia/output.py
@@ -28,6 +28,7 @@
     s, v, p, dv = k.sb, k.dve, k.pool, k.sem("po.dv")
     v.wait_ge(k.sem("po.pe"), 1)
     v.tensor_copy(s["po"][:].rearrange("p c t -> p (c t)"), bank[:, 0 : TOK * CHUNKS]).then_inc(dv, 1)
+    p.wait_ge(k.sem("mg.r"), 32)
     p.wait_ge(dv, 3)
     p.remote_dma_broadcast_einops(s["rv"][:], s["po"][:].rearrange("p c t -> p (c t)"), remote_sem=k.sem("po.r"), local_sem=k.sem("mg.l"),
                                   rearrange="R p (S f) -> S p R f")
~~~

The kernel likely passes. The Pool then waits for the peers' gate.send, which stands behind mg.sq 3, so their Squares come before the write of rv. A deadlock is unlikely, since gate.send precedes the send on each Pool queue.

~~~text
tile_stack_unet_mamba780_pythia1b.py: 34 modules, 1663 lines
Relative error of output 0 in the simulator: 2.764e-03
Relative error of output 1 in the simulator: 4.465e-03
Relative error of output 2 in the simulator: 5.302e-03
1 passed
~~~

## Why

In src/mamba/plan.py sqj ends at MA byte 7840, while rv in src/pythia/plan.py begins at 7680, so core 0's broadcast into rv meets the peers' sqj. The change moved p_output.send ahead of m_output.project, whose DVE wait for mg.r 32 had preceded it. gate.send raises mg.r behind mg.sq 3; the chain left, through mo.r and mg.r24, covers mg.sq 1, not 3. The changed kernel stopped with a RaceCondition on rv; core 1's message names sqj, ordered through Activation instruction 123 while the Square was 125. With a Pool wait for mg.r 32 before the broadcast as the one further edit, the kernel passed.

In this kernel the broadcast into rv held behind a wait for mg.r 32, on DVE or Pool, and failed where its order after the peers' Squares rested on the mo.r chain.

Read before the verdict: src/schedule.py:82-161, src/pythia/plan.py:1-38, src/common/arena.py:1-35, src/mamba/plan.py:1-61, src/pythia/config.py:1-15, src/pythia/output.py:1-47, src/mamba/output.py:1-75, src/mamba/ssd.py:1-77, src/mamba/gate.py:1-48, src/pythia/attention.py:1-52.
